# Will this change to a Trainium2 kernel pass its check?

The kernel runs 4 model parts in a row (eva02, gmlpl, whispd, pythia410) on the 8 cores of one Trainium2 chip. It is written with Tile and Bass and kept as a source tree under src/, which a build step joins into one file. The check builds it, runs it in the instruction-level simulator with the race detector on, and compares the outputs with a reference. The source before the change passes.

## The change

~~~diff
--- a/src/common/columns.py
+++ b/src/common/columns.py
@@ -29,6 +29,15 @@
         return t
     def turn(self, env, ident, s):
         return self.turn_dve(env, s, self.turn_pe(env, ident, s))
+    def piece(self, env, ident, s, bank):
+        ps = env.arena.bank16(bank, self.n)
+        t = s.pe(env.nc.tensor.transpose(ps, self.rows[:], ident[:self.n, :self.n]))
+        yield
+        wait(env.nc.scalar, t)
+        u = s.act(env.nc.scalar.copy(self.cols[:], ps))
+        s.keep(t, ident, self.rows)
+        s.keep(u, self.cols)
+        return u
     def block(self, name, n):
         return self.cols[:, self.first[name]:self.first[name] + n]
     def __call__(self, name, j=0, rows=None):
--- a/src/eva02/ffn.py
+++ b/src/eva02/ffn.py
@@ -25,7 +25,7 @@
         first, *rest = self.pair_of
         self.part(first, kt)
         for i in rest:
-            for j in (kt,) if kt < c.KT - 2 else (c.KT - 2, c.KT - 1) if kt == c.KT - 1 else ():
+            for j in (kt,) if kt < c.KT - 4 else range(c.KT - 4, c.KT) if kt == c.KT - 1 else ():
                 self.part(i, j)
     def silu(self, i):
         nc, p, s = self.env.nc, self.p, self.s
@@ -59,6 +59,7 @@
         self.gate.s = s
         st = self.gate.multiply(self.i, None)
         s.keep(shared_stats.turn_out(self.env, s, self.k, self.w.hst, self.w.st_rows, 6, st), self.env.arena.pairs[3])
+        return st
 def normalize(env, s, w, mv_ready):
     wait(env.nc.vector, mv_ready)
     for i in range(w.n):
--- a/src/eva02/steps.py
+++ b/src/eva02/steps.py
@@ -107,9 +107,6 @@
     with Section(env, "eva_gate_last") as s:
         last.start(s)
         env.rank_on(env.nc.vector)
-def finish_last(env, last):
-    with Section(env, "eva_gate_out") as s:
-        last.finish(s)
 def gate_and_sums(env, k, p, pair):
     w = p.w["b"]
     with Section(env, "eva_gate_a") as s:
--- a/src/gmlpl/project.py
+++ b/src/gmlpl/project.py
@@ -3,18 +3,22 @@
 from src.gmlpl import config as c
 class GateHalf:
     def __init__(self, env, s, p, k, w):
-        self.env, self.s, self.p, self.w, self.done = env, s, p, w, [None, None]
-        for i in range(w.n):
-            env.nc.tensor.matmul(env.arena.bank(i, c.CH), lhsT=k.ones[:], rhs=p.bv[:], start=True, stop=False)
-        s.keep(s.now("pe"), k.ones)
+        self.env, self.s, self.p, self.k, self.w, self.done = env, s, p, k, w, [None, None]
+    def biases(self):
+        for i in range(self.w.n):
+            mm = self.env.nc.tensor.matmul(self.env.arena.bank(i, c.CH), lhsT=self.k.ones[:], rhs=self.p.bv[:], start=True, stop=False)
+        self.s.keep(self.s.pe(mm), self.k.ones)
+    def part(self, i, kt):
+        p, w = self.p, self.w
+        mm = self.env.nc.tensor.matmul(self.env.arena.bank(i, c.CH), lhsT=w.ht[:, kt, i * 128:(i + 1) * 128], rhs=p.win[:, kt, 1, :], start=False, stop=kt == c.KT - 1)
+        if kt == c.KT - 1:
+            self.done[i] = self.s.pe(mm)
+            self.s.keep(self.done[i], p.bv, w.ht, p.win)
     def block(self, kt, ready=None):
-        nc, p, w = self.env.nc, self.p, self.w
-        wait(nc.tensor, ready)
-        for i in range(w.n):
-            mm = nc.tensor.matmul(self.env.arena.bank(i, c.CH), lhsT=w.ht[:, kt, i * 128:(i + 1) * 128], rhs=p.win[:, kt, 1, :], start=False, stop=kt == c.KT - 1)
-            if kt == c.KT - 1:
-                self.done[i] = self.s.pe(mm)
-                self.s.keep(self.done[i], p.bv, w.ht, p.win)
+        wait(self.env.nc.tensor, ready)
+        self.part(0, kt)
+        for j in (kt,) if kt < c.KT - 3 else range(c.KT - 3, c.KT) if kt == c.KT - 1 else ():
+            self.part(1, j)
     def activate(self):
         nc, p, w, s = self.env.nc, self.p, self.w, self.s
         for i, tile in enumerate(w.tiles):
--- a/src/gmlpl/spatial.py
+++ b/src/gmlpl/spatial.py
@@ -12,12 +12,13 @@
             tr = nc.tensor.transpose(ps[:, (i - j) * 128:(i - j + 1) * 128], p.wpos[:, i, j * 128:(j + 1) * 128], k.ident[:])
         wait(nc.scalar, s.pe(tr))
         done.append(s.act(nc.scalar.copy(p.wt[:, j, j * 128:], ps)))
+        s.keep(done[-1], p.wt, *env.arena.homes([banks[j % len(banks)]]))
+    s.keep(s.now("pe"), p.wpos, k.ident)
+def mask_positions(env, s, p):
+    for j in range(c.TILES):
         diag = p.wt[:, j, j * 128:(j + 1) * 128]
-        wait(nc.gpsimd, done[-1])
-        t = s.pool(nc.gpsimd.affine_select(out=diag, in_=diag, pattern=[[1, 128]], compare_op=Alu.is_ge, fill=0.0, base=0, channel_multiplier=-1))
-    s.keep(s.now("pe"), p.wpos, k.ident)
+        t = s.pool(env.nc.gpsimd.affine_select(out=diag, in_=diag, pattern=[[1, 128]], compare_op=Alu.is_ge, fill=0.0, base=0, channel_multiplier=-1))
     s.keep(t, p.wt)
-    return done
 def norm_gate(env, s, p, w, ready):
     nc = env.nc
     wait(nc.vector, ready)
--- a/src/gmlpl/steps.py
+++ b/src/gmlpl/steps.py
@@ -5,30 +5,24 @@
 from src.common.warm import prime, warm
 from src.gmlpl import config as c
 from src.gmlpl import output, project, spatial
-def ahead(env, k, p):
-    pairs = env.arena.pairs
-    with Section(env, "gmlp_ahead") as s:
-        t = p.cols.turn(env, k.ident, s)
-        s.keep(t, pairs[3], p.cols.cols)
-        done = spatial.turn_positions(env, s, p, k, (2, 3))
-        s.keep(done[-2:], pairs[1])
-def project_in(env, k, p, wave, idle=0, main=True):
+def project_in(env, k, p, wave, beside):
     w, pairs = p.w[wave], env.arena.pairs
     with Section(env, f"gmlp_in_{wave}") as s:
-        warm(env, s, k, idle)
         prime(env, s, k, Act.Gelu_apprx_tanh)
         v = project.GateHalf(env, s, p, k, w)
-        env.fill.put(s, 1)
-        ready = turn_slots(env, s, k, w.rows, w.ht, (4, 5, 6), p.cols, "g_a", "b_a", (1, 3, 5), v.block)
+        used = []
+        def ahead():
+            v.biases()
+            used.append(beside(s))
+        ready = turn_slots(env, s, k, w.rows, w.ht, (4, 5, 6), p.cols, "g_a", "b_a", (1, 3, 5), v.block, extra=ahead)
         s.keep(ready, p.cols.cols)
-        s.keep(ready[-3:], pairs[2], pairs[3])
         st = v.activate()
+        spatial.turn_positions(env, s, p, k, (2, 3, 4, 5), [ready, used])
         t = shared_stats.turn_out(env, s, k, w.vst, w.st_rows, 6, st, ready)
         s.keep(t, pairs[3])
-        if main:
-            s.keep(project.main_half(env, s, p, w, (2, 3, 4), ready), pairs[1], pairs[2])
 def project_main(env, k, p, wave):
     with Section(env, f"gmlp_main_{wave}") as s:
+        spatial.mask_positions(env, s, p)
         s.keep(project.main_half(env, s, p, p.w[wave], (2, 3, 4)), *env.arena.pairs[1:3])
 def norm_gate(env, k, p, wave):
     w = p.w[wave]
--- a/src/schedule.py
+++ b/src/schedule.py
@@ -43,24 +43,21 @@
     wload.source(env, w, stream)
     eload.second(env, e, stream)
     eva.project(env, k, e, pipe)
-    Source(env, w, k, env.fill)
+    Source(env, w, k, env.fill, (e.cols2, w.cols, g.cols))
     eload.third(env, e, stream)
     wload.small(env, w, stream)
-    wload.attention_weights(env, w, stream)
     with meet(env, "a", ea.land[:]) as m:
         eva.attend(env, pipe, 4, turn_over=True)
         m.scatter(ea.part[:], a=16)
     gload.win(env, g, stream, after=ea.land)
     k.select(env)
-    eva.attend(env, pipe, 2)
-    eva.columns(env, k, e.cols2, w.cols)
     with meet(env, "a", *[r[:] for r in ea.rows]) as m:
-        eva.attend(env, pipe, 1)
+        eva.attend(env, pipe, 3)
         eva.own_rows(env, k, e, pipe)
         for part in ea.xn:
             m.gather(part[:], SPREAD, a=16)
     gload.rows(env, g, stream, after=ea.rows[-1])
-    gload.wout(env, g, stream)
+    wload.attention_weights(env, w, stream)
     with meet(env, "b", eb.land[:]) as m:
         eva.attend(env, pipe)
         m.scatter(eb.part[:], a=16)
@@ -75,22 +72,20 @@
     with meet(env, "a", ea.land[:]) as m:
         eva.down(env, k, e, "a")
         m.scatter(ea.part[:], a=16)
-    wload.ffn_weights(env, w, stream, after=ea.land)
     eva.gate_and_seeds(env, k, e, 1)
+    gload.wout(env, g, stream, after=eb.ht)
     with meet(env, "a", *[r[:] for r in ga.rows], env.y0[0:2]) as m:
         eva.finish(env, k, e, "a", 1, OwnNorm(env, ga))
         for part in ga.xn:
             m.gather(part[:], SPREAD, a=16)
         m.gather(ea.out[:], TO_DRAM, a=16)
-    last = LastSlot(env, e, k, eb, 0)
+    last = LastSlot(env, e, k, eb, 1)
     with meet(env, "b", eb.st_all[:]) as m:
         eva.gate(env, k, e, "b", [1], (0, 2))
         eva.gate_last(env, last)
-        gmlp.ahead(env, k, g)
-        eva.finish_last(env, last)
+        gmlp.project_in(env, k, g, "a", last.finish)
         m.gather(eb.st_rows[:], STATS)
     with meet(env, "a", ga.st_all[:]) as m:
-        gmlp.project_in(env, k, g, "a", main=False)
         m.gather(ga.st_rows[:], STATS)
     wenter.residual_rows(env, w)
     eva.store(env, ea)
@@ -113,7 +108,8 @@
         whisp.self_norm(env, k, w)
         m.scatter(eb.part[:, 0:2, :], a=16)
         whisp.self_attend(env, k, w)
-        pload.keys(env, q, stream, pcache.CHUNKS[:3], after=w.ht)
+        wload.ffn_weights(env, w, stream, after=w.ht)
+        pload.keys(env, q, stream, pcache.CHUNKS[:3])
         m.gather(w.mix[:], STATS)
     down.rest(env.fill)
     enter = Enter(env, g, k, gb)
--- a/src/whispd/source.py
+++ b/src/whispd/source.py
@@ -2,10 +2,12 @@
 from src.common.section import wait
 from src.whispd import config as c
 class Source:
-    def __init__(self, env, p, k, fill):
+    def __init__(self, env, p, k, fill, columns):
         self.env, self.nc, self.p, self.k = env, env.nc, p, k
         for kt in range(c.KT):
             fill.add(lambda s, bank, kt=kt: self.turn(s, bank, kt))
+        for cols in columns:
+            fill.add(lambda s, bank, cols=cols: cols.piece(env, k.ident, s, bank))
         for g, halves in ((0, (0,)), (0, (1,)), (1, (0, 1))):
             fill.add(lambda s, bank, g=g, halves=halves: self.keys(s, bank, g, halves), needs=halves == (0,))
         for i in range(c.ST):
~~~

## Review

The diff rewrites project_in in src/gmlpl/steps.py so that turn_slots receives extra=ahead and turn_positions receives banks 2 to 5. What do the present lines of that file import, and in what order do its sections keep banks and pairs?

~~~text
$ cat -n src/gmlpl/steps.py | sed -n '1,75p'
1	from concourse.mybir import ActivationFunctionType as Act
2	from src.common import shared_stats
3	from src.common.rows import turn_slots
4	from src.common.section import Section, wait
5	from src.common.warm import prime, warm
6	from src.gmlpl import config as c
7	from src.gmlpl import output, project, spatial
8	def ahead(env, k, p):
9	    pairs = env.arena.pairs
10	    with Section(env, "gmlp_ahead") as s:
11	        t = p.cols.turn(env, k.ident, s)
12	        s.keep(t, pairs[3], p.cols.cols)
13	        done = spatial.turn_positions(env, s, p, k, (2, 3))
14	        s.keep(done[-2:], pairs[1])
15	def project_in(env, k, p, wave, idle=0, main=True):
16	    w, pairs = p.w[wave], env.arena.pairs
17	    with Section(env, f"gmlp_in_{wave}") as s:
18	        warm(env, s, k, idle)
19	        prime(env, s, k, Act.Gelu_apprx_tanh)
20	        v = project.GateHalf(env, s, p, k, w)
21	        env.fill.put(s, 1)
22	        ready = turn_slots(env, s, k, w.rows, w.ht, (4, 5, 6), p.cols, "g_a", "b_a", (1, 3, 5), v.block)
23	        s.keep(ready, p.cols.cols)
24	        s.keep(ready[-3:], pairs[2], pairs[3])
25	        st = v.activate()
26	        t = shared_stats.turn_out(env, s, k, w.vst, w.st_rows, 6, st, ready)
27	        s.keep(t, pairs[3])
28	        if main:
29	            s.keep(project.main_half(env, s, p, w, (2, 3, 4), ready), pairs[1], pairs[2])
30	def project_main(env, k, p, wave):
31	    with Section(env, f"gmlp_main_{wave}") as s:
32	        s.keep(project.main_half(env, s, p, p.w[wave], (2, 3, 4)), *env.arena.pairs[1:3])
33	def norm_gate(env, k, p, wave):
34	    w = p.w[wave]
35	    with Section(env, f"gmlp_norm_{wave}") as s:
36	        done, mv = shared_stats.collect(env, s, k, w.st_all, w.mv, w.n, 6, c.EPS)
37	        s.keep(done, env.arena.pairs[3])
38	        spatial.norm_gate(env, s, p, w, mv)
39	def mix(env, k, p, between):
40	    w, pairs = p.w["a"], env.arena.pairs
41	    with Section(env, "gmlp_mix_a") as s:
42	        ps_done, mv = shared_stats.collect(env, s, k, w.st_all, w.mv, w.n, 6, c.EPS)
43	        s.keep(ps_done, pairs[3])
44	        done = between(s)
45	        warm(env, s, k, 2)
46	        wait(env.nc.tensor, done)
47	        env.fill.put(s, 3, (7, 3, 2))
48	        warm(env, s, k, 1)
49	        normed = spatial.norm_gate(env, s, p, w, mv)
50	        mixed = spatial.mix(env, s, p, k, w, (4, 5, 6), normed, ps_done)
51	        s.keep(mixed, pairs[2], pairs[3], w.u)
52	        t = output.partial(env, s, p, w, slice(1, 192, 2), 96, 0, p.part3, mixed)
53	        s.keep(t, p.part3)
54	def partials(env, k, p):
55	    w = p.w["a"]
56	    with Section(env, "gmlp_partials_a") as s:
57	        for i in range(w.n):
58	            t = output.partial(env, s, p, w, slice(i * 128, (i + 1) * 128), 128, (2, 0)[i], w.part[:, i, :], [None] * c.CK)
59	            s.keep(t, w.part)
60	def finish(env, k, p, wave, x, pair):
61	    with Section(env, f"gmlp_out_{wave}") as s:
62	        output.own_rows(env, s, p, k, p.w[wave], x, pair)()
63	def store(env, w):
64	    rows = slice(w.tokens.start, w.tokens.stop)
65	    env.nc.sync.dma_start(out=env.outs[1][rows, :].rearrange("(i p) d -> i p d", p=128), in_=env.y1[w.tiles[0]:w.tiles[-1] + 1])
~~~

The lines show the order turn_slots, activate, turn_out in project_in, with pairs[2] and pairs[3] kept at lines 24 and 27, and turn_slots imported from src/common/rows.py at line 3. How does turn_slots use the banks 4, 5, 6, does it call an extra argument, and what does it return as ready?

~~~text
$ cat -n src/common/rows.py | sed -n '1,60p'
1	from concourse.mybir import AluOpType as Alu
2	from concourse.mybir import ActivationFunctionType as Act
3	from src.common.section import wait
4	def turn_slots(env, s, k, rows, dst, banks, cols, gain, bias, on_act, follow, lag=2, extra=None, free=None):
5	    nc, n, kts, width = env.nc, rows[0].shape[1], dst.shape[1], rows[0].shape[2]
6	    ready = []
7	    for kt in range(kts):
8	        ps = env.arena.bank16(banks[kt % len(banks)], n * 128)
9	        wait(nc.tensor, free if kt < len(banks) else ready[kt - len(banks)])
10	        for b in range(n):
11	            part, at = divmod(kt * 128, width)
12	            tr = nc.tensor.transpose(ps[:, b * 128:(b + 1) * 128], rows[part][:, b, at:at + 128], k.ident[:])
13	        t = s.pe(tr)
14	        if kt == lag and extra:
15	            extra()
16	        if kt >= lag:
17	            follow(kt - lag, ready[kt - lag])
18	        g, o = cols(gain, kt), cols(bias, kt)
19	        if kt in on_act:
20	            wait(nc.scalar, t)
21	            ready.append(s.act(nc.scalar.activation(out=dst[:, kt, :], in_=ps, func=Act.Identity, scale=g, bias=o)))
22	        else:
23	            wait(nc.vector, t)
24	            ready.append(s.dve(nc.vector.tensor_scalar(out=dst[:, kt, :], in0=ps, scalar1=g, scalar2=o, op0=Alu.mult, op1=Alu.add)))
25	    s.keep(t, *rows, k.ident)
26	    for kt in range(kts - lag, kts):
27	        follow(kt, ready[kt])
28	    return ready
~~~

Line 14 of src/common/rows.py calls extra when kt equals lag, before the first follow, and line 28 returns one token per kt. In the new code extra runs v.biases and last.finish. What do the gate, its banks and LastSlot.finish do in src/eva02/ffn.py, which the diff changes?

~~~text
$ cat -n src/eva02/ffn.py | sed -n '1,66p'
1	from concourse.mybir import AluOpType as Alu
2	from concourse.mybir import ActivationFunctionType as Act
3	from src.common import shared_stats
4	from src.common.section import wait
5	from src.common.warm import prime, warm
6	from src.eva02 import config as c
7	class Gate:
8	    def __init__(self, env, s, p, k, w, pair_of, free=None):
9	        self.env, self.s, self.p, self.k, self.w, self.pair_of, self.done = env, s, p, k, w, pair_of, {}
10	    def biases(self):
11	        for pair in self.pair_of.values():
12	            for g in range(2):
13	                mm = self.env.nc.tensor.matmul(self.env.arena.pair(pair, c.FF)[:, g, :], lhsT=self.k.ones[:], rhs=self.p.bgu[:, g, :], start=True, stop=False)
14	        self.s.keep(self.s.pe(mm), self.k.ones)
15	    def part(self, i, kt):
16	        nc, p, w = self.env.nc, self.p, self.w
17	        ps = self.env.arena.pair(self.pair_of[i], c.FF)
18	        for g in range(2):
19	            mm = nc.tensor.matmul(ps[:, g, :], lhsT=w.ht[:, kt, i * 128:(i + 1) * 128], rhs=p.wgu[:, kt, g, :], start=False, stop=kt == c.KT - 1)
20	        if kt == c.KT - 1:
21	            self.done[i] = self.s.pe(mm)
22	            self.s.keep(self.done[i], w.ht, p.wgu, p.bgu)
23	    def block(self, kt, ready=None):
24	        wait(self.env.nc.tensor, ready)
25	        first, *rest = self.pair_of
26	        self.part(first, kt)
27	        for i in rest:
28	            for j in (kt,) if kt < c.KT - 2 else (c.KT - 2, c.KT - 1) if kt == c.KT - 1 else ():
29	                self.part(i, j)
30	    def silu(self, i):
31	        nc, p, s = self.env.nc, self.p, self.s
32	        wait(nc.scalar, self.done.get(i))
33	        t = s.act(nc.scalar.activation(out=p.silu[i % 2][:], in_=self.env.arena.pair(self.pair_of[i], c.FF)[:, 0, :], func=Act.Silu))
34	        s.keep(t, p.silu[i % 2])
35	        return t
36	    def multiply(self, i, silu):
37	        nc, p, w, s = self.env.nc, self.p, self.w, self.s
38	        ps = self.env.arena.pair(self.pair_of[i], c.FF)
39	        wait(nc.vector, silu)
40	        hid = s.dve(nc.vector.tensor_tensor(out=w.hid[:, i, :], in0=ps[:, 1, :], in1=p.silu[i % 2][:], op=Alu.mult))
41	        wait(nc.vector, hid)
42	        st = s.dve(nc.vector.bn_stats(out=w.hst[:, i, :], in_=w.hid[:, i, :]))
43	        s.keep(hid, self.env.arena.pairs[self.pair_of[i]], p.silu[i % 2])
44	        s.keep(st, w.hid, w.hst)
45	        return st
46	    def activate(self, i):
47	        return self.multiply(i, self.silu(i))
48	class LastSlot:
49	    def __init__(self, env, p, k, w, pair):
50	        self.env, self.p, self.k, self.w, self.pair, self.i = env, p, k, w, pair, w.n - 1
51	    def start(self, s):
52	        self.gate = Gate(self.env, s, self.p, self.k, self.w, {self.i: self.pair})
53	        self.gate.biases()
54	        for kt in range(c.KT):
55	            self.gate.block(kt)
56	        prime(self.env, s, self.k, Act.Silu)
57	        s.keep([self.gate.done[self.i], self.gate.silu(self.i)], self.env.arena.pairs[self.pair])
58	    def finish(self, s):
59	        self.gate.s = s
60	        st = self.gate.multiply(self.i, None)
61	        s.keep(shared_stats.turn_out(self.env, s, self.k, self.w.hst, self.w.st_rows, 6, st), self.env.arena.pairs[3])
62	def normalize(env, s, w, mv_ready):
63	    wait(env.nc.vector, mv_ready)
64	    for i in range(w.n):
65	        t = s.dve(env.nc.vector.tensor_scalar(out=w.hid[:, i, :], in0=w.hid[:, i, :], scalar1=w.mv[:, i, 0:1], scalar2=w.mv[:, i, 1:2], op0=Alu.subtract, op1=Alu.mult))
66	    s.keep(t, w.mv, w.hid)
~~~

The diff calls shared_stats.turn_out both inside last.finish and after turn_positions in project_in. Which bank and which tiles does turn_out in src/common/shared_stats.py write, and on what does it wait?

~~~text
$ cat -n src/common/shared_stats.py | sed -n '1,45p'
1	from src.common.norm import STATS, power
2	from src.common.section import wait
3	def turn_out(env, s, k, st, rows, bank, ready, free=None):
4	    nc = env.nc
5	    n = st.shape[1] * STATS
6	    ps = env.arena.bank(bank, 128, n)
7	    wait(nc.tensor, ready, free)
8	    turned = s.pe(nc.tensor.transpose(ps, st[:].rearrange("p n s -> p (n s)"), k.ident32[:]))
9	    s.keep(turned, st, k.ident32)
10	    wait(nc.vector, turned)
11	    t = s.dve(nc.vector.tensor_copy(rows[:], ps))
12	    s.keep(t, rows)
13	    return t
14	def collect(env, s, k, everyone, mv, n, bank, eps, free=None):
15	    nc = env.nc
16	    cols = n * STATS
17	    ps = env.arena.bank(bank, 8 * cols).rearrange("p (r s) -> p r s", r=8)
18	    wait(nc.tensor, free)
19	    for r in range(8):
20	        tr = nc.tensor.transpose(ps[:, r, :], everyone[:, r, :], k.ident32[:cols, :cols])
21	    t = s.pe(tr)
22	    s.keep(t, everyone, k.ident32)
23	    wait(nc.vector, t)
24	    for i in range(n):
25	        t = s.dve(nc.vector.bn_aggr(out=mv[:, i, :], in_=ps[:, :, i * STATS:(i + 1) * STATS]))
26	    done = power(env, s, mv[:, :, 1], eps, k.power[:].to_broadcast([128, n]), t)
27	    s.keep(done, k.power)
28	    return t, done
~~~

In shared_stats.py the transpose at line 8 lands in env.arena.bank(6) and the copy at line 11 follows it; LastSlot.finish runs it at line 61 of ffn.py. In rows.py extra runs after the kt 2 transpose, whose bank is also 6, and before its reader at line 24. Do bank and bank16 in src/common/arena.py give bank 6 the same bytes?

~~~text
$ cat -n src/common/arena.py | sed -n '1,60p'
1	from concourse import mybir
2	BF16, F32, U8 = mybir.dt.bfloat16, mybir.dt.float32, mybir.dt.uint8
3	WIDTH = {BF16: 2, F32: 4, U8: 1}
4	BASE = 16512
5	TOP = 229312
6	HOME = (0, 0, 1, 1, 2, 2, 3, 4)
7	class Zone:
8	    def __init__(self, nc, name, start, end):
9	        self.nc, self.name, self.start, self.end, self.at, self.high = nc, name, start, end, start, start
10	    def take(self, name, shape, dtype=BF16):
11	        size = WIDTH[dtype]
12	        for n in shape[1:]:
13	            size *= n
14	        size = (size + 31) // 32 * 32
15	        assert self.at + size <= self.end, f"zone {self.name}: {name} needs {size} bytes, {self.end - self.at} left"
16	        tensor = self.nc.alloc_sbuf_tensor_at(name, list(shape), dtype, offset=self.at)
17	        self.at += size
18	        self.high = max(self.high, self.at)
19	        return tensor
20	    def rewind(self, to=None):
21	        self.at = self.start if to is None else to
22	class Arena:
23	    def __init__(self, nc, zones):
24	        self.nc = nc
25	        assert nc.sbuf_base <= BASE
26	        self.slab = nc.alloc_sbuf_tensor("arena", [128, TOP - nc.sbuf_base], U8)
27	        at, self.zones = BASE, {}
28	        for name, size in zones:
29	            self.zones[name] = Zone(nc, name, at, at + size)
30	            at += size
31	        assert at <= TOP, f"zones reach {at - TOP} bytes past the end"
32	        self.pairs = [nc.alloc_psum_tensor(f"banks{i}", [128, 1 + (i < 3), 512], F32) for i in range(5)]
33	    def __getitem__(self, name):
34	        return self.zones[name]
35	    def homes(self, banks):
36	        return [self.pairs[i] for i in sorted({HOME[b] for b in banks})]
37	    def bank(self, i, n=512, rows=128):
38	        return self.pairs[HOME[i]][:rows, i % 2 if i < 6 else 0, :n]
39	    def bank16(self, i, n=1024, rows=128):
40	        return self.pairs[HOME[i]][:].bitcast(BF16)[:rows, i % 2 if i < 6 else 0, :n]
41	    def pair(self, i, n=512, rows=128):
42	        return self.pairs[i][:rows, :, :n]
~~~

Lines 38 and 40 of src/common/arena.py give both views of bank 6 the start of pairs[3]; the overlay is open against the kt 2 slot. Other open hazards: turn_positions banks 2 to 5 against ready, the mask moved to the next section, load order. Which lines of src/ give the lag, extra and stats shapes that decide the overlay?

~~~text
$ grep -rnE 'extra=|lag=|turn_slots\(|STATS =|hst =|hst, |KT =|KT, |"hst"|hid =|\.fill\.|turn_positions' src
src/gmlpl/config.py:3:KT = D // 128
src/gmlpl/plan.py:11:        self.win = t("g_win", [128, c.KT, 2, c.CH])
src/gmlpl/plan.py:43:        self.ht = t(f"g_ht_{w}", [128, c.KT, n * 128])
src/gmlpl/steps.py:13:        done = spatial.turn_positions(env, s, p, k, (2, 3))
src/gmlpl/steps.py:21:        env.fill.put(s, 1)
src/gmlpl/steps.py:22:        ready = turn_slots(env, s, k, w.rows, w.ht, (4, 5, 6), p.cols, "g_a", "b_a", (1, 3, 5), v.block)
src/gmlpl/steps.py:47:        env.fill.put(s, 3, (7, 3, 2))
src/gmlpl/pieces.py:9:        for kt in range(0, c.KT, 2):
src/gmlpl/pieces.py:10:            env.fill.add(lambda s, bank, kt=kt: self.turn(s, bank, kt))
src/gmlpl/pieces.py:12:            env.fill.add(lambda s, bank, i=i: self.gate(s, bank, i), needs=i == 0)
src/gmlpl/pieces.py:14:            env.fill.add(lambda s, bank, m=m: self.main(s, bank, m))
src/gmlpl/spatial.py:4:def turn_positions(env, s, p, k, banks, free=None):
src/schedule.py:159:        eva.pieces(env, len(env.fill.left))
src/common/norm.py:4:STATS = 6
src/common/section.py:38:            self.env.fill.settle(self)
src/common/rows.py:4:def turn_slots(env, s, k, rows, dst, banks, cols, gain, bias, on_act, follow, lag=2, extra=None, free=None):
src/common/exchange.py:5:STATS = "R p f -> S p R f"
src/whispd/self_attention.py:60:    ps = env.arena.bank16(bank, c.KT * c.T).rearrange("p (k h t) -> p k h t", k=c.KT, h=2)
src/whispd/config.py:4:KT = D // 128
src/whispd/plan.py:9:        self.wckv = t("w_wckv", [128, c.KT, 2, c.COLS])
src/whispd/plan.py:10:        self.wqkv = t("w_wqkv", [128, c.KT, 3, c.COLS])
src/whispd/plan.py:12:        self.wcq = t("w_wcq", [128, c.KT, c.COLS])
src/whispd/plan.py:13:        self.wup = t("w_wup", [128, c.KT, c.FF])
src/whispd/plan.py:31:        self.memt = t("w_memt", [128, c.KT, c.SRC])
src/whispd/plan.py:34:        self.wo = t("w_wo", [128, c.KT, c.D])
src/whispd/plan.py:35:        self.wco = t("w_wco", [128, c.KT, c.D])
src/whispd/plan.py:37:        self.hid = t("w_hid", [128, c.FK, c.T])
src/whispd/plan.py:65:        self.ht = t("w_ht", [128, c.KT, c.T])
src/whispd/plan.py:73:        self.mixt = t("w_mixt", [128, c.KT, c.T])
src/whispd/plan.py:74:        self.cmixt = t("w_cmixt", [128, c.KT, c.OWN])
src/whispd/steps.py:19:        env.fill.put(s, len(env.fill.left), (7, 5))
src/whispd/steps.py:42:        env.fill.put(s, 2, (7, 5))
src/whispd/steps.py:54:        env.fill.put(s, 2, (7, 6))
src/whispd/steps.py:60:            env.fill.put(s, 1)
src/whispd/steps.py:65:        env.fill.put(s, len(env.fill.left), (6, 7))
src/whispd/steps.py:77:        hid = ffn.up(env, s, p, (0, 1, 2), ready)
src/whispd/cross_attention.py:18:    env.fill.put(s, 1, hold=True)
src/whispd/cross_attention.py:25:    env.fill.settle(s)
src/pythia410/config.py:3:KT = D // 128
src/pythia410/project.py:33:            shape = [128, c.KT, c.B]
(70 lines in all)
~~~

The previous lines put both views of bank 6 on the same bytes. A float32 word left there and read as bfloat16 could yield a non-finite number, so the kind of failure depends on the simulator. Which lines of lib/concourse treat NaN or non-finite values?

~~~text
$ grep -rnE 'isnan|isfinite|require_finite|nonfinite|NaN' lib/concourse
(library or docs, not printed)
~~~

STATS is 6 in src/common/norm.py line 4 and lag keeps the default 2 at the gMLP call. The earlier library grep pointed to line 5033 of lib/concourse/bass_interp.py, where a finite check is on by default. At which places there is that setting applied?

~~~text
$ grep -rnE 'require_finite|require_nnan|non-finite|nonfinite|isfinite|isnan' lib/concourse/bass_interp.py
(library or docs, not printed)
~~~

STATS is 6 and line 43 of src/gmlpl/plan.py makes ht with n times 128 columns, so the overlay shape needs the plan. How many tiles has each wave in src/gmlpl/plan.py, how are its rows shaped and which dtype do its stats tiles take?

~~~text
$ cat -n src/gmlpl/plan.py | sed -n '1,60p'
1	from concourse import bass
2	from src.common.arena import F32
3	from src.common.columns import Columns
4	from src.common.norm import NormBuffers, STATS
5	from src.gmlpl import config as c
6	class Plan:
7	    def __init__(self, env, k):
8	        a, s = env.arena, env.src
9	        t = a["front"].take
10	        env.gmlp_weights = a["front"].at
11	        self.win = t("g_win", [128, c.KT, 2, c.CH])
12	        self.wout = t("g_wout", [128, c.CK, c.D])
13	        at = a["front"].at
14	        self.wpos = t("g_wpos", [128, c.TILES, c.TOKENS])
15	        env.gmlp_positions = at, a["front"].at
16	        self.wt = t("g_wt", [128, c.TILES, c.TOKENS])
17	        self.gs = t("g_gs", [128, c.CH])
18	        self.bs = t("g_bs", [128, c.CH])
19	        self.v = [t(f"g_v{i}", [128, c.CH]) for i in range(c.TILES)]
20	        t = a["link"].take
21	        self.bv = t("g_bv", [1, c.CH])
22	        self.bpos = t("g_bpos", [1, c.TOKENS])
23	        self.bout = t("g_bout", [1, c.D])
24	        me = env.rank_on(env.nc.sync)
25	        vec = [(n, s("gmlpl_" + n + "0"), 128) for n in ("g_a", "b_a")]
26	        vec += [("b_u", env.ins["gmlpl_b_in0"][bass.ds(me * c.CH, c.CH)], 128)]
27	        self.cols = Columns(env, a["link"], "g", 6, vec)
28	        for w in c.WAVES:
29	            a["wave_" + w].rewind()
30	        self.w = {w: Wave(env, a["wave_" + w], k, w, env.eva_part_end[w]) for w in c.WAVES}
31	        self.part3 = a["wave_a"].take("g_part3", [96, c.D])
32	class Wave:
33	    def __init__(self, env, zone, k, w, clear):
34	        t, n = zone.take, len(c.WAVES[w])
35	        self.name, self.tiles, self.n = w, c.WAVES[w], n
36	        self.tokens = slice(self.tiles[0] * 128, self.tiles[-1] * 128 + 128)
37	        parts, width = range(c.PARTS[w]), c.D // c.PARTS[w]
38	        self.xn = [t(f"g_xn{i}_{w}", [c.OWN, width]) for i in parts]
39	        self.part = t(f"g_part_{w}", [128, n, c.D])
40	        self.out = t(f"g_out_{w}", [c.OWN, c.D])
41	        self.ln = NormBuffers(zone, f"g_ln_{w}", c.OWN, c.D, k.power)
42	        self.rows = [t(f"g_rows{i}_{w}", [128, n, width]) for i in parts]
43	        self.ht = t(f"g_ht_{w}", [128, c.KT, n * 128])
44	        self.land = t(f"g_land_{w}", [128, n, c.D])
45	        self.u = t(f"g_u_{w}", [128, c.CK, n * 128])
46	        self.vst = t(f"g_vst_{w}", [128, n, STATS], F32)
47	        self.st_rows = t(f"g_str_{w}", [n * STATS, 128], F32)
48	        self.st_all = t(f"g_sta_{w}", [n * STATS, 8, 128], F32)
49	        zone.rewind(max(zone.at, clear))
50	        self.mv = t(f"g_mv_{w}", [128, n, 2], F32)
~~~

The LastSlot tiles hst and st_rows belong to the eva02 wave b, which the gMLP plan does not show. With which shapes and dtypes are hst, st_rows and hid made in src/eva02, and what are its tile counts?

~~~text
$ grep -rnE 'hst|st_rows|self\.hid|EvaWave|Wave\(|range\(|^D =|KT =|FF =|n = |self\.n|F32' src/eva02/plan.py
1:from src.common.arena import F32
9:        self.x = [t(f"e_x{i}", [128, c.D]) for i in range(c.SLOTS)]
10:        self.xn = [t(f"e_xn{i}", [128, c.D]) for i in range(c.SLOTS)]
16:        self.ga = t("e_ga", [128, 2, c.KT], F32)
18:        self.ln1 = [NormBuffers(a["front"], f"e_ln1_{i}", 128, c.D, k.power) for i in range(c.SLOTS)]
19:        self.turnsin = [t("e_turnsin0", [128, c.TOKENS])]
22:        self.wdown = t("e_wdown", [c.FFW, c.FFK, c.D])
26:        self.silu = [t(f"e_silu{i}", [128, c.FF]) for i in range(2)]
32:        self.sin = t("e_sin", [128, c.TOKENS])
35:        self.bq8 = t("e_bq8", [128, 1], F32)
38:        self.neg = [t(f"e_neg{i}", [128, 1], F32) for i in range(2)]
39:        self.sum = [t(f"e_sum{i}", [128, 1], F32) for i in range(2)]
40:        self.p = [t(f"e_p{i}", [128, c.TOKENS]) for i in range(2)]
41:        self.pt = [t(f"e_pt{i}", [128, c.TOKENS]) for i in range(2)]
44:        self.w = {w: Wave(env, a["wave_" + w], k, w) for w in c.WAVES}
48:        t, n, own = zone.take, len(c.WAVES[w]), c.own_rows(w)
49:        self.name, self.slots, self.own, self.n = w, c.WAVES[w], own, n
51:        parts, width = range(c.PARTS[w]), c.D // c.PARTS[w]
60:        self.x1 = t(f"e_x1_{w}", [own, c.D], F32)
61:        self.xn = [t(f"e_xn2{i}_{w}", [own, width]) for i in parts]
62:        self.ln = NormBuffers(zone, f"e_ln2_{w}", own, c.D, k.power)
63:        self.hid = t(f"e_hid_{w}", [128, n, c.FF])
64:        self.hst = t(f"e_hst_{w}", [128, n, STATS], F32)
65:        self.st_rows = t(f"e_str_{w}", [n * STATS, 128], F32)
66:        self.st_all = t(f"e_sta_{w}", [n * STATS, 8, 128], F32)
67:        self.mv = t(f"e_mv_{w}", [128, n, 2], F32)
68:        self.hidt = t(f"e_hidt_{w}", [c.FFW, c.FFK, n * 128])
~~~

Plan lines confirm n times STATS rows of 128 float32 columns in both waves. The gate silu and pairs[1] now cross from section eva_gate_last into gmlp_in_a. Which ticks does a Section in src/common/section.py keep per tensor?

~~~text
$ cat -n src/common/section.py | sed -n '1,75p'
1	from collections import namedtuple
2	Tick = namedtuple("Tick", "line n")
3	class Line:
4	    def __init__(self, tc, name, step=1):
5	        self.sem, self.step, self.n = tc.alloc_semaphore(name), step, 0
6	    def mark(self, inst):
7	        inst.then_inc(self.sem, self.step)
8	        self.n += self.step
9	        return Tick(self, self.n)
10	    @property
11	    def now(self):
12	        return Tick(self, self.n)
13	def flat(ticks):
14	    for t in ticks:
15	        if isinstance(t, (list, tuple)) and not isinstance(t, Tick):
16	            yield from flat(t)
17	        elif t is not None:
18	            yield t
19	def wait(engine, *ticks):
20	    top = {}
21	    for t in flat(ticks):
22	        if t.n > top.get(t.line, 0):
23	            top[t.line] = t.n
24	    for line, n in top.items():
25	        engine.wait_ge(line.sem, n)
26	class Section:
27	    def __init__(self, env, name):
28	        self.env, self.name, self.done = env, name, {}
29	        self.lines, self.kept, self.used, self.primed = env.lines, {}, {}, None
30	    def __enter__(self):
31	        for line in self.lines.values():
32	            line.n = 0
33	        self.guard = self.env.tc.tile_critical(name=self.name, done=self.done)
34	        self.guard.__enter__()
35	        return self
36	    def __exit__(self, *error):
37	        if error[0] is None:
38	            self.env.fill.settle(self)
39	            for (_, line), (ap, n) in self.kept.items():
40	                self.done.setdefault((line.sem, n), []).append(ap)
41	            for line in self.lines.values():
42	                if line.n:
43	                    self.done.setdefault((line.sem, line.n), [])
44	        return self.guard.__exit__(*error)
45	    def pe(self, inst):
46	        return self.lines["pe"].mark(inst)
47	    def act(self, inst):
48	        return self.lines["act"].mark(inst)
49	    def dve(self, inst):
50	        return self.lines["dve"].mark(inst)
51	    def pool(self, inst):
52	        return self.lines["pool"].mark(inst)
53	    def now(self, name):
54	        return self.lines[name].now
55	    def keep(self, ticks, *tensors):
56	        for tick in flat([ticks]):
57	            for tensor in tensors:
58	                key = tensor.name, tick.line
59	                if tick.n > self.kept.get(key, (None, 0))[1]:
60	                    self.kept[key] = tensor[:], tick.n
~~~

The earlier lines leave open the wave sizes and the number of kt steps, which decide that kt 2 exists and that bank 6 holds 256 columns. Which values do the config files under src/ give to WAVES, D, TILES and SLOTS?

~~~text
$ grep -rnE '^(WAVES|D|D,.*|CH|TILES|SLOTS|KT|TOKENS|PARTS|CK|FF)\b.*=' src
src/gmlpl/config.py:2:D = 768
src/gmlpl/config.py:3:KT = D // 128
src/gmlpl/config.py:4:CH = 384
src/gmlpl/config.py:5:CK = CH // 128
src/gmlpl/config.py:7:TILES = 4
src/gmlpl/config.py:8:TOKENS = 128 * TILES
src/gmlpl/config.py:10:WAVES = {"a": (0, 1), "b": (2, 3)}
src/gmlpl/config.py:12:PARTS = {"a": 2, "b": 1}
src/whispd/config.py:3:D = 768
src/whispd/config.py:4:KT = D // 128
src/whispd/config.py:14:FF = 384
src/pythia410/config.py:2:D = 1024
src/pythia410/config.py:3:KT = D // 128
src/pythia410/config.py:10:FF = 512
src/eva02/config.py:2:SLOTS = len(ORDER)
src/eva02/config.py:3:TOKENS = 128 * SLOTS
src/eva02/config.py:4:D = 1024
src/eva02/config.py:5:KT = D // 128
src/eva02/config.py:9:FF = 336
src/eva02/config.py:12:PARTS = {"a": 2, "b": 1}
src/eva02/config.py:13:WAVES = {"a": (0, 1), "b": (2, 3, 4)}
~~~

Section keeps ticks per tensor (section.py 55-60); the lines that order its entry were not read. The configs give 6 kt steps, 2 tiles in gMLP wave a and 3 slots in EVA wave b, so the overlay is complete. Moved silu, cols, weight loads, fill and mask stay unclosed. Does the simulator report the overlaid float words as non-finite?

## Verdict

1. The change runs LastSlot.finish inside gmlp_in_a, as extra of turn_slots; before, it ran in its own section, eva_gate_out.
2. Firing hazard, bank 6. rows.py line 8 gives kt 2 the third bank of (4, 5, 6), bank 6. Lines 11-15 transpose kt 2, then call extra, and line 24 lets DVE read kt 2 only afterwards. finish calls turn_out with bank 6 (ffn.py line 61), which transposes w.hst there (shared_stats.py lines 6-8). arena.py lines 38 and 40 start both views at the same bytes of pairs[3].
3. Extent: EVA wave b has 3 slots and STATS is 6, so 18 partitions receive 128 float32 words, 512 bytes. The gMLP slot holds 2 times 128 bfloat16 columns, also 512 bytes. DVE then reads these words as bfloat16 into ht[:, 2, :].
4. Order: PE writes both in order, and DVE waits for turned before its later kt 2 read. A race or deadlock there is unlikely.
5. Kind: low halves of float32 means are near-random bfloat16 bits, likely including exponent 255 and values near 1e38. The matmuls and bn_stats squares likely overflow or carry NaN.
6. Open: silu and pairs[1] across sections, cols pieces in fill, turn_positions banks 2 to 5 with [ready, used], the later mask, and the moved weight loads. No lines closed them; the overlay weighs most.

Forecast: NaN or inf.

## The check

~~~text
tile_stack_eva02_gmlpl_whispd_pythia410.py: 50 modules, 2756 lines
E   concourse.bass_interp.WorkerFailure: Worker process crashed during simulation: 1 (exit code 1), 2 (exit code 1), 3 (exit code 1), 4 (exit code 1), 5 (exit code 1), 6 (exit code 1), 7 (exit code 1), 8 (exit code 1)
E   Worker 1 raised bass_rust.NonfiniteError: banks3 has 5 nan elements, 0.0152587890625%
E   caused by RuntimeError: in instruction I-1845: OpDebugInfo(OpDebugInfoData { op_name: None, tensorizer_id: None, filename: Some("tile_stack_eva02_gmlpl_whispd_pythia410.py"), lineno: Some(1320), bass_funcname: Some("common_rows__turn_slots"), kernel_name: Some("test_tile_stack_eva02_gmlpl_whispd_pythia410:timed_kernel"), 
E   (The other workers' errors are in this exception's `raised`, and on stderr.)
1 failed
~~~

## Finding the cause

The check reports NaN in banks3 from turn_slots, as the bank 6 overlay predicts. A cure likely places the turn_out of finish in bank 2, already freed by the gate; src/gmlpl/spatial.py, named in the diff, holds its next writer. Does turn_positions wait on its free ticks before its first write to bank 2?

~~~text
$ cat -n src/gmlpl/spatial.py | sed -n '1,30p'
1	from concourse.mybir import AluOpType as Alu
2	from src.common.section import wait
3	from src.gmlpl import config as c
4	def turn_positions(env, s, p, k, banks, free=None):
5	    nc = env.nc
6	    done = []
7	    for j in range(c.TILES):
8	        n = (c.TILES - j) * 128
9	        ps = env.arena.bank16(banks[j % len(banks)], n)
10	        wait(nc.tensor, free if j < len(banks) else done[j - len(banks)])
11	        for i in range(j, c.TILES):
12	            tr = nc.tensor.transpose(ps[:, (i - j) * 128:(i - j + 1) * 128], p.wpos[:, i, j * 128:(j + 1) * 128], k.ident[:])
13	        wait(nc.scalar, s.pe(tr))
14	        done.append(s.act(nc.scalar.copy(p.wt[:, j, j * 128:], ps)))
15	        s.keep(done[-1], p.wt, *env.arena.homes([banks[j % len(banks)]]))
16	    s.keep(s.now("pe"), p.wpos, k.ident)
17	def mask_positions(env, s, p):
18	    for j in range(c.TILES):
19	        diag = p.wt[:, j, j * 128:(j + 1) * 128]
20	        t = s.pool(env.nc.gpsimd.affine_select(out=diag, in_=diag, pattern=[[1, 128]], compare_op=Alu.is_ge, fill=0.0, base=0, channel_multiplier=-1))
21	    s.keep(t, p.wt)
22	def norm_gate(env, s, p, w, ready):
23	    nc = env.nc
24	    wait(nc.vector, ready)
25	    out = []
26	    for i, tile in enumerate(w.tiles):
27	        v = p.v[tile][:]
28	        t = s.dve(nc.vector.tensor_scalar(out=v, in0=v, scalar1=w.mv[:, i, 0:1], scalar2=w.mv[:, i, 1:2], op0=Alu.subtract, op1=Alu.mult))
29	        wait(nc.vector, t)
30	        t = s.dve(nc.vector.tensor_tensor(out=v, in0=v, in1=p.gs[:], op=Alu.mult))
~~~

The same cure depends on who runs finish and which pair LastSlot holds. Which lines of src/ construct LastSlot, call its finish or start, and pass an extra to turn_slots?

~~~text
$ grep -rnE 'LastSlot|last\.|extra|turn_out\(|gate_last' src
src/gmlpl/steps.py:17:        ready = turn_slots(env, s, k, w.rows, w.ht, (4, 5, 6), p.cols, "g_a", "b_a", (1, 3, 5), v.block, extra=ahead)
src/gmlpl/steps.py:21:        t = shared_stats.turn_out(env, s, k, w.vst, w.st_rows, 6, st, ready)
src/gmlpl/pieces.py:62:        s.keep(turn_out(self.env, s, self.k, self.w.vst, self.w.st_rows, bank, ready), *self.env.arena.homes([bank]))
src/schedule.py:12:from src.eva02.ffn import LastSlot, normalize
src/schedule.py:82:    last = LastSlot(env, e, k, eb, 1)
src/schedule.py:85:        eva.gate_last(env, last)
src/schedule.py:86:        gmlp.project_in(env, k, g, "a", last.finish)
src/common/rows.py:4:def turn_slots(env, s, k, rows, dst, banks, cols, gain, bias, on_act, follow, lag=2, extra=None, free=None):
src/common/rows.py:14:        if kt == lag and extra:
src/common/rows.py:15:            extra()
src/common/shared_stats.py:3:def turn_out(env, s, k, st, rows, bank, ready, free=None):
src/eva02/steps.py:76:def gate_slots(env, s, k, p, w, slots, pair_of=(0, 1, 0), extra=None, beside=None):
src/eva02/steps.py:84:            if extra:
src/eva02/steps.py:85:                extra()
src/eva02/steps.py:86:        ready = turn_slots(env, s, k, w.rows, w.ht, (4, 5, 6), p.cols2, "g_m", "b_m", (1, 3, 5), g.block, extra=ahead)
src/eva02/steps.py:98:        t = shared_stats.turn_out(env, s, k, w.hst, w.st_rows, 6, st, ready)
src/eva02/steps.py:105:        gate_slots(env, s, k, p, p.w["b"], [0], extra=lambda: own.seed_ffn(env, s, p, k, p.w["a"], pair, True))
src/eva02/steps.py:106:def gate_last(env, last):
src/eva02/steps.py:107:    with Section(env, "eva_gate_last") as s:
src/eva02/steps.py:108:        last.start(s)
src/eva02/ffn.py:48:class LastSlot:
src/eva02/ffn.py:61:        s.keep(shared_stats.turn_out(self.env, s, self.k, self.w.hst, self.w.st_rows, 6, st), self.env.arena.pairs[3])
~~~

The lines answer yes: turn_positions waits on free at line 10 before its first transpose into bank 2, and schedule.py line 82 gives LastSlot pair 1, whose banks 2 and 3 are read by the end of multiply. Does the kernel pass when finish turns its statistics in the first bank of that pair and returns the tick of that copy?

The run names banks3 with 5 nan elements in turn_slots. rows.py line 8 places kt 2 in bank 6, lines 12-15 transpose it and then call extra, and only line 24 reads it on DVE. The diff made extra call LastSlot.finish, whose turn_out at bank 6 writes 18 partitions of 128 float32 words over the same 512 bytes (arena.py lines 38 and 40). Five elements are 0.0152587890625% of 128 times 256, the view of kt 2. Before the change finish had its own section, so bank 6 held no slot in flight. The gate's own pair is free after multiply: silu has read its first bank, multiply reads the second, and turn_out waits for st, which follows both. turn_positions waits for ready and used before reusing it.

~~~diff
--- a/src/eva02/ffn.py
+++ b/src/eva02/ffn.py
@@ -58,8 +58,9 @@
     def finish(self, s):
         self.gate.s = s
         st = self.gate.multiply(self.i, None)
-        s.keep(shared_stats.turn_out(self.env, s, self.k, self.w.hst, self.w.st_rows, 6, st), self.env.arena.pairs[3])
-        return st
+        t = shared_stats.turn_out(self.env, s, self.k, self.w.hst, self.w.st_rows, 2 * self.pair, st)
+        s.keep(t, self.env.arena.pairs[self.pair])
+        return t
 def normalize(env, s, w, mv_ready):
     wait(env.nc.vector, mv_ready)
     for i in range(w.n):
~~~

The NaN in banks3 should disappear, since bank 6 keeps the kt 2 transpose until DVE reads it. The kernel likely passes; the parts that stayed open, chiefly the moved weight loads and the fill pieces, could still show a second fault.

~~~text
tile_stack_eva02_gmlpl_whispd_pythia410.py: 50 modules, 2757 lines
Relative error of output 0 in the simulator: 5.331e-03
Relative error of output 1 in the simulator: 6.434e-03
Relative error of output 2 in the simulator: 7.832e-03
Relative error of output 3 in the simulator: 8.294e-03
1 passed
~~~

## Why

In src/common/rows.py, turn_slots transposes kt 2 into bank 6 and calls extra before DVE reads that slot at line 24. The change made extra run LastSlot.finish, whose call of turn_out (src/eva02/ffn.py) also wrote bank 6; bank and bank16 in src/common/arena.py start it at the same bytes of pairs[3]. Float32 statistics on 18 partitions thus replaced part of the bfloat16 transpose, and the run stopped in turn_slots with 5 nan elements in banks3. The patch moved this turn_out to bank 2, in the gate's own pair, and kept and returned its copy's tick; that run passed, without separating these parts.

The EVA wave b statistics that LastSlot.finish turns failed in bank 6 between the kt 2 transpose and its read; they held in bank 6 in their own section, and in bank 2 inside gmlp_in_a.

Read before the verdict: src/gmlpl/steps.py:1-75, src/common/rows.py:1-60, src/eva02/ffn.py:1-66, src/common/shared_stats.py:1-45, src/common/arena.py:1-60, src/gmlpl/plan.py:1-60, src/common/section.py:1-75.
